# Will this change to a Trainium2 kernel pass its check?

The kernel runs 3 model parts in a row (loftr, wavlm, wan) on the 8 cores of one Trainium2 chip. It is written with Tile and Bass and kept as a source tree under src/, which a build step joins into one file. The check builds it, runs it in the instruction-level simulator with the race detector on, and compares the outputs with a reference. The source before the change passes.

## The change

~~~diff
--- a/src/loftr/config.py
+++ b/src/loftr/config.py
@@ -8,9 +8,10 @@
 FLOOR = 1e-6
 COLUMN_VECTORS = (
     ("loftr_g_a", 6, 128, None), ("loftr_b_a", 6, 128, None),
-    ("loftr_g_m", 6, 128, None), ("loftr_b_m", 6, 128, None), ("loftr_b_mup", 12, 128, None),
+    ("loftr_g_m", 6, 128, None), ("loftr_b_m", 6, 128, None),
 )
 OWN_VECTORS = (("loftr_b_q", 1, 128, own_heads), ("loftr_b_k", 1, 128, own_heads))
-ROW_BIASES = ("b_o", "b_mdown")
+ROW_BIASES = ("b_o", "b_mdown", "b_v", "b_mup")
+N_ROWS = 5
 SHARDS = {}
 
--- a/src/loftr/load.py
+++ b/src/loftr/load.py
@@ -2,7 +2,7 @@
 from src.common.own import own_heads, own_tokens
 from src.common.stream import Load
 from src.common.types import CHUNK, PART
-from src.loftr.config import ROW_BIASES, TILES
+from src.loftr.config import D, N_ROWS, ROW_BIASES, TILES
 LOADS = [
     *(Load(f"loftr.w_{name}", own=128) for name in "kqv"), Load("loftr.w_o"), Load("loftr.w_mup:0"), Load("loftr.w_mup:1"),
     Load("loftr.w_mdown:0", gate="loftr.mix"), Load("loftr.w_mdown:1"),
@@ -18,9 +18,11 @@
 def small(k, batch):
     nc, t = k.nc, k.live
     t["loftr.rows"], t["loftr.causal"] = rows, mask = k.sbuf("loftr.rows"), k.sbuf("loftr.causal")
-    nc.gpsimd.memset(rows[0:3, :], 0.0)
+    nc.gpsimd.memset(rows[0:N_ROWS, :], 0.0)
     for i, name in enumerate(ROW_BIASES):
-        batch.add(rows, rows[i : i + 1, :], k.ins["loftr_" + name].rearrange("(o c) -> o c", o=1))
+        if name != "b_v":
+            src = k.ins["loftr_" + name].rearrange("(o c) -> o c", c=D)
+            batch.add(rows, rows[i : i + src.shape[0], :], src)
     batch.add(mask, mask[:], nc.inline_tensor(causal_table(), name="loftr_causal")[:, :])
     t["loftr.v"] = v = k.sbuf("loftr.v")
     nc.gpsimd.memset(v[:], 1.0)
--- a/src/loftr/mlp.py
+++ b/src/loftr/mlp.py
@@ -1,63 +1,91 @@
 from src.common.exchange import SLOTS, TILE_MAJOR_ROWS, by_token, store
+from src.common.halves import two_parts
 from src.common.linear import accumulate, row_bias
-from src.common.norm import layer_stats, normalize
+from src.common.norm import inverse_root, normalize
+from src.common.pipe import copy
 from src.common.transpose import columns_with_gain, rows_to_columns
 from src.common.types import ACT, ALU, BF16
-from src.loftr.config import D, EPS, ROW_BIASES, TILES, TOKENS
-class Project:
-    def __init__(self, k, name, lhs):
-        self.k, self.name, self.lhs = k, name, lhs
-        self.ps = [k.psum([TOKENS, 384]) for _ in range(2)]
-    def step(self, n, w, first, kt, last):
-        k, lo = self.k, 384 * n
-        pairs = [(self.lhs[:, first + i, :], w[:, i, lo : lo + 384]) for i in range(kt)]
-        if first == 0:
-            pairs.insert(0, row_bias(k, k.live["loftr.rows"], 3, ROW_BIASES.index("b_" + self.name), lo, lo + 384, TOKENS))
-        accumulate(k.nc, self.ps[n][:], pairs, start=first == 0, stop=last)
-    def finish(self, n, out, add):
-        at = slice(384 * n, 384 * n + 384)
-        self.k.nc.vector.tensor_tensor(out[:, at], self.ps[n][:], add[:, at], ALU.add)
+from src.loftr.config import EPS, N_ROWS, ROW_BIASES, TILES, TOKENS
+CHUNKS = (slice(0, 384), slice(384, 768))
+def row_index(name):
+    return ROW_BIASES.index(name)
 def out_projection(k):
+    nc, t = k.nc, k.live
+    w, mix, rows, x = t["loftr.w_o"], t["loftr.mix_in"], t["loftr.rows"], t["loftr.x"]
+    t["loftr.x2_ps"] = banks = [k.psum([TOKENS, 384]) for _ in CHUNKS]
+    for ps, at in zip(banks, CHUNKS):
+        pick, row = row_bias(k, rows, N_ROWS, row_index("b_o"), at.start, at.stop, TOKENS)
+        accumulate(nc, ps[:], [(pick, row), (k.consts.ident[0:TOKENS, 0:TOKENS], x[:, at])], stop=False)
+    start_up(k)
+    raw = k.small("ln80_raw", [TOKENS, 2, nc.vector.BN_STATS_DIM])
+    for n, (ps, at) in enumerate(zip(banks, CHUNKS)):
+        accumulate(nc, ps[:], [(mix[:, i, :], w[:, i, at]) for i in range(6)], start=False)
+        nc.vector.bn_stats(raw[:, n, :], ps[:])
+    mv, rstd, shift = k.small("ln80_mv", [TOKENS, nc.vector.BN_AGGR_DIM]), k.small("ln80_rstd", [TOKENS, 1]), k.small("ln80_shift", [TOKENS, 1])
+    nc.vector.bn_aggr(mv[:], raw[:])
+    inverse_root(k, rstd[:], mv[:, 1:2], EPS)
+    t["loftr.x2n"] = x2n = k.sbuf("loftr.x2n")
+    nc.vector.scalar_tensor_tensor(shift[:], mv[:, 0:1], -1.0, rstd[:], op0=ALU.mult, op1=ALU.mult)
+    nc.scalar.activation(x2n[:, CHUNKS[1]], banks[1][:], ACT.Identity, bias=shift[:], scale=rstd[:])
+    normalize(k, x2n[:, CHUNKS[0]], banks[0][:], mv[:, 0:1], rstd[:])
+def start_up(k):
     t = k.live
-    t["loftr.x2"], t["loftr.x2n"] = x2, x2n = k.sbuf("loftr.x2"), k.sbuf("loftr.x2n")
-    project = Project(k, "o", t["loftr.mix_in"])
-    for n in range(2):
-        project.step(n, t["loftr.w_o"], 0, 6, last=True)
-        project.finish(n, x2, t["loftr.x"])
-    mean, rstd = layer_stats(k, x2, TOKENS, D, EPS, "ln80")
-    normalize(k, x2n[:], x2[:], mean, rstd)
+    t["loftr.up_ps"] = banks = [k.psum([128, 6, TOKENS]) for _ in range(2)]
+    for half, ps in enumerate(banks):
+        column_bias(k, ps, row_index("b_mup") + half)
+def column_bias(k, ps, row):
+    pick = k.consts.ident[0:N_ROWS, row : row + 1].to_broadcast([N_ROWS, TOKENS])
+    for n in range(6):
+        k.nc.tensor.matmul(ps[:, n, :], k.live["loftr.rows"][0:N_ROWS, n * 128 : (n + 1) * 128], pick, start=n == 0, stop=False, skip_group_check=True)
+def residual_parts(k):
+    t = k.live
+    t["loftr.x2_parts"] = high, low = k.sbuf("loftr.x2_high"), k.sbuf("loftr.x2_low")
+    for ps, at in zip(t.pop("loftr.x2_ps"), CHUNKS):
+        two_parts(k, high[:, at], low[:, at], ps[:])
 def up(k):
     nc, t = k.nc, k.live
     h2T, t["loftr.hid"] = k.sbuf("loftr.h2T"), k.sbuf("loftr.hid")
     gain, bias = k.vectors["loftr_g_m"], k.vectors["loftr_b_m"]
     rows_to_columns(k, t["loftr.x2n"], TOKENS, 6, columns_with_gain(k, h2T, gain, bias), per=3)
-    w, bias = [t[f"loftr.w_mup:{i}"] for i in range(2)], k.vectors["loftr_b_mup"]
-    for half in range(2):
-        ps = k.psum([128, 6, TOKENS])
+    residual_parts(k)
+    w = [t[f"loftr.w_mup:{i}"] for i in range(2)]
+    for half, ps in enumerate(t.pop("loftr.up_ps")):
         for n in range(6):
             m = 6 * half + n
-            accumulate(nc, ps[:, n, :], [(w[i // 3][:, i % 3, m * 128 : (m + 1) * 128], h2T[:, i, :]) for i in range(6)])
-        z = k.sbuf("loftr.zh")
-        rows = bias[:, 6 * half : 6 * half + 6].unsqueeze(2).to_broadcast([128, 6, TOKENS])
-        nc.vector.tensor_tensor(z[:], ps[:], rows, ALU.add)
-        nc.scalar.activation(t["loftr.hid"][:, 6 * half : 6 * half + 6, :], z[:], ACT.Gelu_apprx_tanh)
+            for i in range(6):
+                nc.tensor.matmul(ps[:, n, :], w[i // 3][:, i % 3, m * 128 : (m + 1) * 128], h2T[:, i, :], start=False, stop=i == 5, skip_group_check=True)
+        nc.scalar.activation(t["loftr.hid"][:, 6 * half : 6 * half + 6, :], ps[:], ACT.Gelu_apprx_tanh)
+        if half == 0:
+            start_down(k)
+def start_down(k):
+    t = k.live
+    t["loftr.y_ps"] = ps = k.psum([128, 6, TOKENS])
+    column_bias(k, ps, row_index("b_mdown"))
+    for x2 in t["loftr.x2_parts"]:
+        for f in range(6):
+            k.nc.tensor.matmul(ps[:, f, :], x2[:, f * 128 : (f + 1) * 128], k.consts.ident[0:TOKENS, 0:TOKENS], start=False, stop=False, skip_group_check=True)
 def down(k):
     nc, t = k.nc, k.live
-    t["loftr.y"], yT = y, _ = k.sbuf("loftr.y"), k.sbuf("loftr.yT")
-    project = Project(k, "mdown", t["loftr.hid"])
-    for n in range(2):
-        project.step(n, t["loftr.w_mdown:0"], 0, 6, last=False)
-    for n in range(2):
-        project.step(n, t["loftr.w_mdown:1"], 6, 6, last=True)
-        project.finish(n, y, t["loftr.x2"])
-        ps = k.psum([128, 3, TOKENS], BF16)
-        for i in range(3):
-            at = slice(384 * n + i * 128, 384 * n + (i + 1) * 128)
-            nc.tensor.transpose(ps[:, i, :], y[:, at], k.consts.ident[0:TOKENS, 0:TOKENS])
-        of_block = ps[:].rearrange("p k (t j) -> p k j t", j=16)[:, :, :, 0:4]
-        nc.vector.tensor_copy(yT[:, 3 * n : 3 * n + 3, :].rearrange("p k (j t) -> p k j t", j=16), of_block)
+    yT, ps, hid = k.sbuf("loftr.yT"), t["loftr.y_ps"], t["loftr.hid"]
+    of_block = ps[:].rearrange("p k (t j) -> p k j t", j=16)[:, :, :, 0:4]
+    for half in range(2):
+        w = t[f"loftr.w_mdown:{half}"]
+        for f in range(6):
+            for i in range(6):
+                nc.tensor.matmul(ps[:, f, :], w[:, i, f * 128 : (f + 1) * 128], hid[:, 6 * half + i, :], start=False, stop=half == 1 and i == 5, skip_group_check=True)
+    for engine, at in ((nc.scalar, slice(0, 3)), (nc.vector, slice(3, 6))):
+        copy(engine, yT[:, at, :].rearrange("p k (j t) -> p k j t", j=16), of_block[:, at, :, :])
     k.exchange.send(0, SLOTS, yT[:].rearrange("p k t -> p (k t)"))
     k.exchange.wait("wavlm.hT")
+def rows(k):
+    nc, t = k.nc, k.live
+    t["loftr.y"], all_columns, ps = k.sbuf("loftr.y"), k.sbuf("loftr.yT_all"), t.pop("loftr.y_ps")
+    nc.vector.tensor_copy(all_columns[:], ps[:])
+    for n in range(2):
+        turned = k.psum([TOKENS, 384], BF16)
+        for i in range(3):
+            nc.tensor.transpose(turned[:, i * 128 : (i + 1) * 128], all_columns[:, 3 * n + i, :], k.consts.ident)
+        nc.vector.tensor_copy(t["loftr.y"][:, CHUNKS[n]], turned[:])
 def send_output(k):
     k.exchange.send("loftr.y_all", TILE_MAJOR_ROWS, k.live["loftr.y"][:], by_token(k.live["loftr.y_all"], TILES), sizes=dict(t=TILES, j=16))
 def output(k):
--- a/src/loftr/plan.py
+++ b/src/loftr/plan.py
@@ -24,13 +24,14 @@
     Buf("loftr.root", (256,), F32, "loftr.qkv", "loftr.attn", bufs=2),
     Buf("loftr.mix", (8, TOKENS), BF16, "loftr.attn", "loftr.up"),
     Buf("loftr.mix_in", (8, TOKENS), BF16, "start", "loftr.out"),
-    Buf("loftr.x2", (D,), F32, "loftr.out", "loftr.down", rows=TOKENS),
+    Buf("loftr.x2_high", (D,), BF16, "loftr.up", "loftr.up", rows=TOKENS),
+    Buf("loftr.x2_low", (D,), BF16, "loftr.up", "loftr.up", rows=TOKENS),
     Buf("loftr.x2n", (D,), BF16, "loftr.out", "loftr.up", rows=TOKENS),
     Buf("loftr.h2T", (6, TOKENS), BF16, "loftr.up", "loftr.up"),
-    Buf("loftr.zh", (6, TOKENS), F32, "loftr.up", "loftr.up", bufs=2),
     Buf("loftr.hid", (12, TOKENS), BF16, "loftr.up", "loftr.down"),
     Buf("loftr.y", (D,), BF16, "loftr.down", "wan.up", rows=TOKENS),
     Buf("loftr.yT", (6, 64), BF16, "loftr.down", "wavlm.attn"),
+    Buf("loftr.yT_all", (6, TOKENS), BF16, "loftr.down", "loftr.down"),
 ]
 EXCHANGES = {"loftr.mix": ("loftr.mix_in",), "loftr.y": ("wavlm.hT", "wavlm.mix_all")}
 SHARED = {"loftr.y_all": (TILES * PART, D)}
--- a/src/loftr/qkv.py
+++ b/src/loftr/qkv.py
@@ -1,7 +1,7 @@
 from src.common.linear import accumulate, row_bias
 from src.common.norm import inverse_root, normalize
 from src.common.types import ACT, ALU, BF16, PART
-from src.loftr.config import D, EPS
+from src.loftr.config import D, EPS, N_ROWS, ROW_BIASES
 GROUPS = ((0, 2), (2, 4), (4, 5))
 def span(g):
     lo, hi = GROUPS[g]
@@ -68,7 +68,7 @@
                 accumulate(nc, self.ps[g, name], [(t["loftr.w_" + name][:, f, :], self.hT[:, f, span(g)]) for f in range(6)])
         for i in range(lo, hi) if "v" in names else ():
             pairs = [(self.hT[:, f, i * PART : (i + 1) * PART], t["loftr.w_v"][:, f, :]) for f in range(6)]
-            accumulate(nc, self.ps[g, "v"][:, i - lo, :], [row_bias(k, t["loftr.rows"], 3, 2, 0, 128, PART), *pairs])
+            accumulate(nc, self.ps[g, "v"][:, i - lo, :], [row_bias(k, t["loftr.rows"], N_ROWS, ROW_BIASES.index("b_v"), 0, 128, PART), *pairs])
     def exponents(self, g, name):
         nc, ps = self.k.nc, self.ps[g, name]
         self.e[g, name] = e = self.k.sbuf("loftr.e")[:, 0 : ps.shape[1]]
--- a/src/schedule.py
+++ b/src/schedule.py
@@ -30,7 +30,7 @@
     ),
     "loftr.out": (mlp.out_projection, fill(1)),
     "loftr.up": (tables(GELU), mlp.up),
-    "loftr.down": (mlp.down, tables(LOGS), turn_vectors, rope.tables, fill(1)),
+    "loftr.down": (mlp.down, tables(LOGS), mlp.rows, turn_vectors, rope.tables, fill(1)),
     "wavlm.qkv": (
         load("wavlm.w_o", "wavlm.w_up", "wavlm.w_down", "wan.w_mod/a", "wan.w_ck"), wavlm_qkv.qkv,
     ),
~~~

## Review

The diff changes the constant rows in src/loftr/load.py: N_ROWS is 5 and b_v is skipped by its loop. This read asks who writes row index 2 of loftr.rows and what the memset covers.

~~~text
$ cat -n src/loftr/load.py | sed -n '1,60p'
1	from src.common.consts import causal_table
2	from src.common.own import own_heads, own_tokens
3	from src.common.stream import Load
4	from src.common.types import CHUNK, PART
5	from src.loftr.config import ROW_BIASES, TILES
6	LOADS = [
7	    *(Load(f"loftr.w_{name}", own=128) for name in "kqv"), Load("loftr.w_o"), Load("loftr.w_mup:0"), Load("loftr.w_mup:1"),
8	    Load("loftr.w_mdown:0", gate="loftr.mix"), Load("loftr.w_mdown:1"),
9	]
10	def tokens(k):
11	    k.live["loftr.x_all"] = [k.sbuf("loftr.x_all") for _ in range(TILES)]
12	    for i, tile in enumerate(k.live["loftr.x_all"]):
13	        k.nc.sync.dma_start(out=tile[:], in_=k.ins["loftr_x"][PART * i : PART * i + PART, :])
14	def rows(k, batch):
15	    k.live["loftr.x"] = x = k.sbuf("loftr.x")
16	    for i in range(TILES):
17	        batch.add(x, x[CHUNK * i : CHUNK * i + CHUNK, :], k.ins["loftr_x"][own_tokens(k.pids[batch.queue], i), :])
18	def small(k, batch):
19	    nc, t = k.nc, k.live
20	    t["loftr.rows"], t["loftr.causal"] = rows, mask = k.sbuf("loftr.rows"), k.sbuf("loftr.causal")
21	    nc.gpsimd.memset(rows[0:3, :], 0.0)
22	    for i, name in enumerate(ROW_BIASES):
23	        batch.add(rows, rows[i : i + 1, :], k.ins["loftr_" + name].rearrange("(o c) -> o c", o=1))
24	    batch.add(mask, mask[:], nc.inline_tensor(causal_table(), name="loftr_causal")[:, :])
25	    t["loftr.v"] = v = k.sbuf("loftr.v")
26	    nc.gpsimd.memset(v[:], 1.0)
27	def own(k, batch):
28	    rows = k.live["loftr.rows"]
29	    batch.add(rows, rows[2:3, 0:128], k.ins["loftr_b_v"].rearrange("(o c) -> o c", o=1)[:, own_heads(k.pids[batch.queue], 128)])
~~~

Lines 28-29 of src/loftr/load.py write b_v to row 2, columns 0 to 127, and line 21 clears rows through the memset that the diff widens. Next, from the plan hunk: what size, rows and lifetimes do loftr.rows, loftr.x, loftr.w_mup and the new tiles have?

~~~text
$ cat -n src/loftr/plan.py | sed -n '1,60p'
1	from src.common.arena import Buf
2	from src.common.types import BF16, F32, PART
3	from src.loftr.config import D, HIDDEN, TILES, TOKENS
4	BUFS = [
5	    *(Buf(f"loftr.w_{name}", (6, 128), BF16, "start", "loftr.attn") for name in "qkv"),
6	    Buf("loftr.w_o", (6, D), BF16, "start", "loftr.out"),
7	    Buf("loftr.w_mup:0", (3, HIDDEN), BF16, "start", "loftr.up"),
8	    Buf("loftr.w_mup:1", (3, HIDDEN), BF16, "start", "loftr.up"),
9	    Buf("loftr.w_mdown:0", (6, D), BF16, "loftr.attn", "loftr.down"),
10	    Buf("loftr.w_mdown:1", (6, D), BF16, "loftr.attn", "loftr.down"),
11	    Buf("loftr.rows", (D,), BF16, "start", "loftr.down"),
12	    Buf("loftr.causal", (128,), BF16, "start", "loftr.attn"),
13	    Buf("loftr.x_all", (D,), BF16, "start", "loftr.attn", bufs=TILES),
14	    Buf("loftr.x", (D,), BF16, "start", "loftr.out", rows=TOKENS),
15	    Buf("loftr.junk", (D,), BF16, "loftr.qkv", "loftr.qkv"),
16	    Buf("loftr.hT", (6, TILES * PART), BF16, "loftr.qkv", "loftr.attn"),
17	    Buf("loftr.e", (256,), F32, "loftr.qkv", "loftr.attn", bufs=4),
18	    Buf("loftr.qT", (TILES * PART,), BF16, "loftr.qkv", "loftr.attn"),
19	    Buf("loftr.kT", (TILES * PART,), BF16, "loftr.qkv", "loftr.attn"),
20	    Buf("loftr.v", (TILES, 2, 65), BF16, "start", "loftr.attn"),
21	    Buf("loftr.k_rows", (4, 128), BF16, "loftr.qkv", "loftr.attn"),
22	    Buf("loftr.s", (2, TILES, 128), BF16, "loftr.qkv", "loftr.attn"),
23	    Buf("loftr.state", (2, 65), BF16, "loftr.qkv", "loftr.attn", bufs=2),
24	    Buf("loftr.root", (256,), F32, "loftr.qkv", "loftr.attn", bufs=2),
25	    Buf("loftr.mix", (8, TOKENS), BF16, "loftr.attn", "loftr.up"),
26	    Buf("loftr.mix_in", (8, TOKENS), BF16, "start", "loftr.out"),
27	    Buf("loftr.x2", (D,), F32, "loftr.out", "loftr.down", rows=TOKENS),
28	    Buf("loftr.x2n", (D,), BF16, "loftr.out", "loftr.up", rows=TOKENS),
29	    Buf("loftr.h2T", (6, TOKENS), BF16, "loftr.up", "loftr.up"),
30	    Buf("loftr.zh", (6, TOKENS), F32, "loftr.up", "loftr.up", bufs=2),
31	    Buf("loftr.hid", (12, TOKENS), BF16, "loftr.up", "loftr.down"),
32	    Buf("loftr.y", (D,), BF16, "loftr.down", "wan.up", rows=TOKENS),
33	    Buf("loftr.yT", (6, 64), BF16, "loftr.down", "wavlm.attn"),
34	]
35	EXCHANGES = {"loftr.mix": ("loftr.mix_in",), "loftr.y": ("wavlm.hT", "wavlm.mix_all")}
36	SHARED = {"loftr.y_all": (TILES * PART, D)}
~~~

The load lines showed row 2 filled by own. From the k.psum and k.sbuf names in the mlp hunk: where are these allocators, row_bias, two_parts and copy defined, and which lines take psum banks?

~~~text
$ grep -rnE 'def (psum|sbuf|small|row_bias|accumulate|two_parts|copy|rows_to_columns|columns_with_gain|turn_vectors|normalize|inverse_root|tables|fill)\b|psum_pool|tile_pool|class Arena|class Kernel' src
src/wan/cross.py:57:    def copy(self, u):
src/wan/rope.py:4:def tables(k):
src/wan/fold.py:34:def row_bias(k):
src/wan/attention.py:35:    def copy(self, u):
src/wan/load.py:12:def small(k, batch):
src/wavlm/attention.py:29:    def copy(self, u):
src/wavlm/load.py:9:def small(k, batch):
src/schedule.py:93:        tc.psum_pool(name="banks", bufs=1) as psum,
src/common/transpose.py:2:def rows_to_columns(k, rows, tokens, tiles, emit, per=None):
src/common/transpose.py:10:def columns_with_gain(k, out, gain, bias):
src/common/norm.py:2:def inverse_root(k, out, x, eps, scale=1.0):
src/common/norm.py:18:def normalize(k, out, x, mean, rstd, engine=None):
src/common/halves.py:45:def two_parts(k, high, low, x):
src/common/warm.py:10:    def fill(self, ns):
src/common/arena.py:44:class Arena:
src/common/arena.py:51:    def sbuf(self, name, rows=None):
src/common/arena.py:56:    def psum(self, shape, dtype=F32, kind="one"):
src/common/pipe.py:2:def copy(engine, out, ps):
src/common/consts.py:15:def tables():
src/common/steps.py:6:def fill(us):
src/common/steps.py:8:def tables(set_name):
src/common/steps.py:31:def turn_vectors(k):
src/common/linear.py:1:def accumulate(nc, out, pairs, start=True, stop=True):
src/common/linear.py:8:def row_bias(k, rows_tile, n_rows, row, lo, hi, tokens):
src/common/kernel.py:13:class Kernel:
src/common/kernel.py:30:    def small(self, name, shape, dtype=F32):
src/loftr/load.py:18:def small(k, batch):
src/loftr/qkv.py:37:    def normalize(self, i):
~~~

The plan gives loftr.rows one row set until loftr.down and the new parts only loftr.up; the grep puts psum at src/common/arena.py:56. Open hazards: PSUM rotation under x2_ps, up_ps and y_ps, SBUF overlap, column vectors, float32 reads by the tensor engine. How does the arena place memory and rotate banks?

~~~text
$ cat -n src/common/arena.py | sed -n '1,66p'
1	import re
2	from dataclasses import dataclass
3	from src.common.stages import at
4	from src.common.types import F32, PART
5	SBUF_BYTES = 209_000
6	BANK = 2048
7	@dataclass(frozen=True)
8	class Buf:
9	    name: str
10	    shape: tuple
11	    dtype: object
12	    first: str
13	    last: str
14	    bufs: int = 1
15	    rows: int = PART
16	    @property
17	    def bytes(self):
18	        n = 4 if self.dtype == F32 else 2
19	        for d in self.shape:
20	            n *= d
21	        return -(-n // 32) * 32
22	    def meets(self, other):
23	        return at(self.first) <= at(other.last) and at(other.first) <= at(self.last)
24	def place(bufs):
25	    placed = []
26	    for b in sorted(bufs, key=lambda b: (-b.bytes * b.bufs, b.name)):
27	        size, low = b.bytes * b.bufs, 0
28	        for start, end, _ in sorted((s, e, o.name) for s, e, o in placed if b.meets(o)):
29	            if start - low >= size:
30	                break
31	            low = max(low, end)
32	        placed.append((low, low + size, b))
33	    top = max(e for _, e, _ in placed)
34	    assert top <= SBUF_BYTES, f"the plan needs {top} bytes of a partition"
35	    return {b.name: s for s, _, b in placed}, top
36	class Live(dict):
37	    def __init__(self, bufs):
38	        super().__init__()
39	        self.bufs, self.stage = bufs, "start"
40	    def __getitem__(self, name):
41	        b = self.bufs.get(name)
42	        assert b is None or at(b.first) <= at(self.stage) <= at(b.last), f"{name} in {self.stage}: planned for {b.first} ... {b.last}"
43	        return super().__getitem__(name)
44	class Arena:
45	    def __init__(self, tc, pool, psum, bufs):
46	        self.tc, self.pool, self.banks = tc, pool, psum
47	        self.bufs = {b.name: b for b in bufs}
48	        assert len(self.bufs) == len(bufs), "two buffers of one name"
49	        self.offsets, self.top = place(bufs)
50	        self.live = Live(self.bufs)
51	    def sbuf(self, name, rows=None):
52	        b = self.bufs[name]
53	        assert at(b.first) <= at(self.live.stage) <= at(b.last), f"{name} taken in {self.live.stage}: planned for {b.first} ... {b.last}"
54	        shape = [rows or b.rows, *b.shape]
55	        return self.pool.tile(shape, b.dtype, name=re.sub(r"\W", "_", name), tag=name, bufs=b.bufs, offset=self.offsets[name])
56	    def psum(self, shape, dtype=F32, kind="one"):
57	        return self.banks.tile(shape, dtype, name="ps_" + kind, tag=kind, **KINDS[kind])
58	KINDS = {
59	    "one": dict(offset=0, bufs=7), "five": dict(offset=0, bufs=5), "sums": dict(offset=5 * BANK, bufs=2),
60	    "warm": dict(offset=7 * BANK, bufs=1),
61	}
~~~

The definition grep names src/schedule.py:93 as the place of the psum pool, and the schedule hunk inserts mlp.rows before turn_vectors. What runs in each step, in which order, and what holds banks?

~~~text
$ cat -n src/schedule.py | sed -n '1,80p'
1	from concourse import mybir
2	from src.common import consts, vectors, warm
3	from src.common.kernel import Kernel
4	from src.common.stages import STAGES
5	from src.common.steps import arrived, batch, close, fetched, fill, ident, load, opened, other_tables, step, tables, turn_vectors, vectors_of
6	from src.loftr import attention, load as loftr_load, mlp, plan as loftr_plan
7	from src.wan import attention as wan_attention, cross, enter, fold, load as wan_load, memory, mlp as wan_mlp, mod
8	from src.wan import out as wan_out, plan as wan_plan, qkv as wan_qkv, rope
9	from src.wavlm import attention as wavlm_attention, load as wavlm_load, mlp as wavlm_mlp, out as wavlm_out
10	from src.wavlm import plan as wavlm_plan, qkv as wavlm_qkv
11	PLAN = [*consts.BUFS, *warm.BUFS, *vectors.BUFS, *loftr_plan.BUFS, *wavlm_plan.BUFS, *wan_plan.BUFS]
12	LOADS = [*loftr_load.LOADS, *wavlm_load.LOADS, *wan_load.LOADS]
13	EXCHANGES = {**loftr_plan.EXCHANGES, **wavlm_plan.EXCHANGES, **wan_plan.EXCHANGES}
14	SHARED = {**loftr_plan.SHARED, **wavlm_plan.SHARED, **wan_plan.SHARED}
15	ORDERED = {getattr(mybir.EngineType, e) for e in ("SP", "PE", "DVE", "Activation", "Pool")}
16	LOGS, EXPS, GELU = "natural_log_exp_and_others", "exp_and_others", "gelu_apprx_tanh_and_others"
17	WORK = {
18	    "start": (
19	        loftr_load.tokens, tables(LOGS), batch("first", "scalar", ident, vectors_of("first"), loftr_load.small),
20	        load("loftr.w_k"), batch("own", "sync", vectors_of("own"), loftr_load.own), load("loftr.w_q", "loftr.w_v", "loftr.w_o"),
21	        batch("rows", "sync", loftr_load.rows), load("loftr.w_mup:0", "loftr.w_mup:1"),
22	        batch("later", "sync", vectors_of("later"), wavlm_load.small, wan_load.small),
23	        opened("loftr.mix"), fill(2.8),
24	    ),
25	    "loftr.qkv": (attention.heads,),
26	    "loftr.attn": (
27	        attention.attend, load("loftr.w_mdown:0", "loftr.w_mdown:1", "wavlm.w_q", "wavlm.w_k", "wavlm.w_v"),
28	        batch("tables", "sync", other_tables, wan_load.angles, wavlm_load.positions),
29	        opened("loftr.y"), fill(1.4),
30	    ),
31	    "loftr.out": (mlp.out_projection, fill(1)),
32	    "loftr.up": (tables(GELU), mlp.up),
33	    "loftr.down": (mlp.down, tables(LOGS), turn_vectors, rope.tables, fill(1)),
34	    "wavlm.qkv": (
35	        load("wavlm.w_o", "wavlm.w_up", "wavlm.w_down", "wan.w_mod/a", "wan.w_ck"), wavlm_qkv.qkv,
36	    ),
37	    "wavlm.attn": (
38	        wavlm_attention.attend, batch("memory", "sync", wan_load.memory, gate="wavlm.mix_all"), load("wan.w_cv"),
39	        opened("wavlm.h2"), wavlm_load.gains, fill(1),
40	    ),
41	    "wavlm.out": (wavlm_out.out_projection,),
42	    "wavlm.gather": (
43	        wavlm_out.gather_rows, arrived("wavlm.h2T"),
44	        tables(EXPS), mod.silu, memory.columns, wavlm_out.residual_rows, load("wan.w_k", "wan.w_q", "wan.w_mod:0/b"), step(mod.modulation, "a"),
45	        step(mod.send, "a"), memory.values, tables(GELU), fill(1.5),
46	    ),
47	    "wavlm.mlp": (wavlm_mlp.mlp, close, opened("wan.x"), tables(LOGS)),
48	    "wan.mod": (memory.keys, load("wan.w_v", "wan.w_mod:1/b", "wan.w_o|0"), fill(1.4)),
49	    "wan.memory": (),
50	    "wavlm.reduce": (step(wavlm_mlp.reduce, fold.gain_and_bias), step(fold.scaled, "k")),
51	    "wavlm.end": (),
52	    "wan.x": (enter.enter,),
53	    "wan.values": (
54	        step(fold.weights, "k"), step(fold.weights, "q"), load("wan.w_o|1", "wan.w_o|2"), fold.column_biases, step(mod.modulation, "b"), step(fold.weights, "v"), fold.row_bias,
55	        fill(2.4),
56	    ),
57	    "wan.qk": (
58	        wan_qkv.rows_copy, step(wan_qkv.project, "k", 0), step(wan_qkv.project, "k", 1), step(wan_qkv.stats, "k"), step(rope.turn, "k", 0),
59	        step(rope.send_stats, "stat_k", "cstat"),
60	        step(wan_qkv.project, "q", 0), step(rope.turn, "k", 1), step(wan_qkv.project, "q", 1), step(wan_qkv.stats, "q"), step(rope.turn, "q", 0),
61	        step(rope.send_stats, "stat_q"), arrived("wan.stat_k_all", "wan.cstat_all", "wan.stat_q_all"),
62	        load("wan.w_o|3", "wan.w_cq|0", "wan.w_cq|2", "wan.w_cq|1"), enter.residual,
63	    ),
64	    "wan.v": (
65	        step(rope.turn, "q", 1), step(wan_qkv.values, (0, 1, 2)), rope.key_scale, memory.key_roots, step(rope.scale_key, 0),
66	        step(rope.scale_key, 1),
67	    ),
68	    "wan.rope": (rope.query_scale, mod.send_late),
69	    "wan.attn": (wan_attention.attend,),
70	    "wan.gates": (
71	        arrived("wan.cv_hbm", "wan.ck_hbm"), load("wan.w_cq|3"), memory.fetch, close,
72	        load("wan.w_co|0", "wan.w_co|2", "wan.w_co|1", "wan.w_co|3", "wan.w_up|0", "wan.w_up|2", "wan.w_up|1", "wan.w_up|3"),
73	        opened("wan.h2"), fill(3), mod.gate2, step(mod.gain, 4),
74	    ),
75	    "wan.out": (wan_out.out_projection,),
76	    "wan.queries": (cross.queries,),
77	    "wan.cross": (cross.cross,),
78	    "wan.crossout": (wan_out.cross_out,),
79	    "wan.gather": (
80	        wan_out.gather_rows, close, fetched("wan.h2a", "wan.h2b"), load("wan.w_down"),
~~~

The definition grep places rows_to_columns and columns_with_gain in src/common/transpose.py, both used inside up in the mlp hunk. How many PSUM allocations do they make and does any operation reset a bank?

~~~text
$ cat -n src/common/transpose.py | sed -n '1,25p'
1	from src.common.types import ACT, ALU, BF16
2	def rows_to_columns(k, rows, tokens, tiles, emit, per=None):
3	    per = per or tiles
4	    for lo in range(0, tiles, per):
5	        n = min(per, tiles - lo)
6	        ps = k.psum([128, n, tokens], BF16)
7	        for i in range(n):
8	            k.nc.tensor.transpose(ps[:, i, :], rows[:, (lo + i) * 128 : (lo + i + 1) * 128], k.consts.ident[0:tokens, 0:tokens])
9	        emit(lo, ps)
10	def columns_with_gain(k, out, gain, bias):
11	    def emit(lo, ps):
12	        n = ps.shape[1]
13	        for i in range(n):
14	            at = slice(lo + i, lo + i + 1)
15	            if lo // n % 2:
16	                k.nc.scalar.activation(out[:, lo + i, :], ps[:, i, :], ACT.Identity, bias=bias[:, at], scale=gain[:, at])
17	            else:
18	                k.nc.vector.tensor_scalar(out[:, lo + i, :], ps[:, i, :], gain[:, at], bias[:, at], op0=ALU.mult, op1=ALU.add)
19	    return emit
~~~

The schedule hunk names fill, tables and turn_vectors, which the definition grep places in src/common/steps.py. Which PSUM does each take while x2_ps, up_ps and y_ps live, and what does turn_vectors expect of the shortened COLUMN_VECTORS?

~~~text
$ cat -n src/common/steps.py | sed -n '1,50p'
1	from src.common import exchange
2	def load(*names):
3	    return lambda k: k.stream.issue(*names)
4	def opened(name, stream=None):
5	    return lambda k: k.exchange.open(name, stream)
6	def fill(us):
7	    return lambda k: k.warm.fill(int(us * 1000))
8	def tables(set_name):
9	    return lambda k: k.nc.scalar.preload_act_table_set(set_name)
10	def batch(name, queue, *adders, gate=""):
11	    def issue(k):
12	        b = k.batch(getattr(k.nc, queue), name)
13	        for add in adders:
14	            add(k, b)
15	        b.issue(gate)
16	    return issue
17	def step(work, *args):
18	    return lambda k: work(k, *args)
19	def close(k):
20	    k.exchange.close()
21	def arrived(*names):
22	    return lambda k: k.exchange.wait(*names)
23	def fetched(*names):
24	    return lambda k: [exchange.fetch(k, name) for name in names]
25	def ident(k, b):
26	    k.consts.add_first(b)
27	def other_tables(k, b):
28	    k.consts.add_later(b)
29	def vectors_of(bank):
30	    return lambda k, b: k.vectors.add(bank, b)
31	def turn_vectors(k):
32	    k.vectors.turn("later")
~~~

The config hunk removes loftr_b_mup from the column vectors, and src/common/vectors.py is where such a list would likely be loaded. How are the vectors packed and does any offset depend on their count?

~~~text
$ cat -n src/common/vectors.py | sed -n '1,55p'
1	from src.common.arena import Buf
2	from src.common.types import BF16, F32
3	from src.loftr.config import COLUMN_VECTORS as LOFTR
4	from src.loftr.config import OWN_VECTORS
5	from src.wan.config import COLUMN_VECTORS as WAN
6	from src.wavlm.config import COLUMN_VECTORS as WAVLM
7	BANKS = {"first": LOFTR, "own": OWN_VECTORS, "later": WAVLM + WAN}
8	SIZES = {name: sum(e[1] for e in entries) for name, entries in BANKS.items()}
9	BUFS = [
10	    Buf("vec.rows_first", (128,), BF16, "start", "loftr.qkv"),
11	    Buf("vec.rows_own", (128,), BF16, "start", "loftr.qkv"),
12	    Buf("vec.rows_later", (128,), BF16, "start", "loftr.down"),
13	    Buf("vec.cols_first", (SIZES["first"],), F32, "start", "loftr.up"),
14	    Buf("vec.cols_own", (SIZES["own"],), F32, "start", "loftr.up"),
15	    Buf("vec.cols_later", (SIZES["later"],), F32, "start", "wan.end"),
16	]
17	class Vectors:
18	    def __init__(self, k):
19	        self.k, self.at, self.banks = k, {}, {}
20	    def add(self, bank, batch):
21	        k = self.k
22	        self.banks[bank] = rows, cols = k.sbuf("vec.rows_" + bank), k.sbuf("vec.cols_" + bank)
23	        k.nc.vector.memset(rows[:], 0.0)
24	        at = 0
25	        for name, n, width, own in BANKS[bank]:
26	            src = k.ins[name]
27	            if len(src.shape) == 2:
28	                src = src.rearrange("o c -> (o c)")
29	            src = src.rearrange("(r p) -> r p", p=width)
30	            if own:
31	                src = src[own(k.pids[batch.queue], n), :]
32	            batch.add(rows, rows[at : at + n, 0:width], src)
33	            while name in self.at:
34	                name += "+"
35	            self.at[name] = (cols, at, n)
36	            at += n
37	    def turn(self, bank):
38	        nc, (rows, cols) = self.k.nc, self.banks.pop(bank)
39	        ps = self.k.psum([128, 128], BF16)
40	        nc.tensor.transpose(ps[:], rows[:], self.k.consts.ident)
41	        nc.vector.tensor_copy(cols[:], ps[:, 0 : SIZES[bank]])
42	    def tile(self, name):
43	        return self.at[name][0]
44	    def __getitem__(self, name):
45	        cols, at, n = self.at[name]
46	        return cols[:, at : at + n]
~~~

Line 59 of src/common/arena.py and lines 4-6 of src/common/transpose.py were read: seven rotating banks, and one bank per rows_to_columns group. Order from the mlp hunk is x2_ps 2, up_ps 2, transposes 2, y_ps 1, exactly 7. Still open: do the docs say what start=True clears, and how start=False then treats the other columns of a bank?

~~~text
$ grep -rnE 'zero.?region|pending.?zero|skip_group_check|start=True|start flag' docs
(library or docs, not printed)
~~~

docs/trainium-docs/memories/02-psum.md, pointed to by the grep at 154-169, says a start=True matmul clears the written bits of its whole bank on the partition quadrants it writes, and that later groups on disjoint columns there overwrite first; column_bias starts at n=0 alone. The residual split in the mlp hunk remains open: which engines, tiles and reads does two_parts use?

~~~text
$ cat -n src/common/halves.py | sed -n '1,60p'
1	from src.common.norm import inverse_root
2	from src.common.types import ALU, BF16
3	from src.common.warm import NS
4	ROWS = 64
5	HALVES = ((0, slice(0, 64)), (1, slice(64, 128)))
6	def bias(k, ps, pick, row, stop=False):
7	    for h, p in HALVES:
8	        k.nc.tensor.matmul(ps[p, :], pick, row(h), start=True, stop=stop)
9	def project(k, ps, lhs, rhs, stop=True):
10	    for i, left in enumerate(lhs):
11	        for h, p in HALVES:
12	            k.nc.tensor.matmul(ps[p, :], left, rhs(i, h), start=False, stop=stop and i == len(lhs) - 1)
13	def stats(k, chunks, eps, name, meanwhile=lambda k: None):
14	    nc = k.nc
15	    raw = k.small(name + "_raw", [128, len(chunks), nc.vector.BN_STATS_DIM])
16	    for i, chunk in enumerate(chunks):
17	        nc.vector.bn_stats(raw[:, i, :], chunk)
18	    both = k.small(name + "_mv", [128, 2])
19	    nc.vector.bn_aggr(both[:], raw[:])
20	    nc.vector.scalar_tensor_tensor(both[:, 1:2], both[:, 0:1], both[:, 0:1], both[:, 1:2], op0=ALU.mult, op1=ALU.add)
21	    ps = k.psum([128, 2])
22	    k.warm.fill(3 * NS)
23	    nc.tensor.matmul(ps[:], k.consts.pair_mean, both[:], start=True, stop=True)
24	    k.warm.fill(4 * NS)
25	    meanwhile(k)
26	    mean, var, rstd = (k.small(name + end, [128, 1]) for end in ("_mean", "_var", "_rstd"))
27	    nc.vector.tensor_copy(mean[:], ps[:, 0:1])
28	    nc.vector.scalar_tensor_tensor(var[:], mean[:], mean[:], ps[:, 1:2], op0=ALU.mult, op1=ALU.subtract)
29	    inverse_root(k, rstd[:], var[:], eps, scale=-1.0)
30	    return mean[:], rstd[:]
31	def turn(k, rows, tiles):
32	    ps = k.psum([128, tiles, 128], BF16)
33	    for i in range(tiles):
34	        k.nc.tensor.transpose(ps[:, i, :], rows[:, i * 128 : (i + 1) * 128], k.consts.ident)
35	    return ps
36	def by_half(ap):
37	    return ap.rearrange("p j (h t) -> p j h t", h=2)
38	def spread(columns, tiles, lo=0, n=None):
39	    n = n or tiles
40	    view = columns.rearrange("p (h j) -> p j h", h=2)[:, lo : lo + n, :]
41	    return view.unsqueeze(3).to_broadcast([128, n, 2, ROWS])
42	def scale_rows(k, out, x, mean, rstd, gain, bias, tmp):
43	    k.nc.vector.scalar_tensor_tensor(tmp, x, mean, gain, op0=ALU.subtract, op1=ALU.mult)
44	    k.nc.vector.scalar_tensor_tensor(out, tmp, rstd, bias, op0=ALU.mult, op1=ALU.add)
45	def two_parts(k, high, low, x):
46	    k.nc.vector.tensor_copy(high, x)
47	    return k.nc.vector.tensor_tensor(low, x, high, ALU.subtract)
~~~

The load hunk adds to a batch made by k.batch (src/common/steps.py:12), and the mlp hunk goes through k.small, which the grep put in src/common/kernel.py with the Kernel class. How is small memory reused, and how are batched copies tied to the tile and its memset?

~~~text
$ cat -n src/common/kernel.py | sed -n '1,75p'
1	from src.common.arena import Arena
2	from src.common.consts import Consts
3	from src.common.exchange import Exchange
4	from src.common.pipe import Pipe
5	from src.common.stream import Batch, Stream
6	from src.common.types import F32
7	from src.common.vectors import Vectors
8	from src.common.warm import Warm
9	class Pids(dict):
10	    def __missing__(self, queue):
11	        self[queue] = queue.partition_id()
12	        return self[queue]
13	class Kernel:
14	    def __init__(self, tc, ins, outs, pool, psum, scratch, bufs, loads, exchanges, shared):
15	        self.tc, self.nc, self.ins, self.outs = tc, tc.nc, ins, outs
16	        self.arena = Arena(tc, pool, psum, bufs)
17	        self.scratch = scratch
18	        self.sbuf, self.psum = self.arena.sbuf, self.arena.psum
19	        self.live = self.arena.live
20	        self.pids = Pids()
21	        self.exchange = Exchange(self, exchanges, shared)
22	        self.stream = Stream(self, loads)
23	        self.vectors = Vectors(self)
24	        self.consts = Consts(self)
25	        self.warm = Warm(self)
26	        self._pipe_sets = []
27	    @property
28	    def pid(self):
29	        return self.pids[self.nc.sync]
30	    def small(self, name, shape, dtype=F32):
31	        return self.scratch.tile(shape, dtype, name=name, tag=name)
32	    def mark(self, name, instruction):
33	        self.exchange.sent[name] = instruction
34	        return instruction
35	    def pipe_semaphores(self):
36	        if not self._pipe_sets:
37	            self._pipe_sets = [[self.tc.alloc_semaphore(f"pipe{i}_{e}") for e in ("pe", "dve", "act")] for i in range(Pipe.SETS)]
38	        self._pipe_sets.append(self._pipe_sets.pop(0))
39	        return self._pipe_sets[-1]
40	    def batch(self, queue, name):
41	        return Batch(self, queue, name)
~~~

halves.py lines 46-47 make two vector operations without PSUM allocation; kernel.py line 5 places Batch in src/common/stream.py. The two copies of the ROW_BIASES loop become three, with b_mup two rows high. Does Batch count or size its copies, and what orders the memset and readers of loftr.rows?

~~~text
$ cat -n src/common/stream.py | sed -n '1,80p'
1	import re
2	from dataclasses import dataclass
3	from src.common.order import after
4	from src.common.own import own_heads, own_share
5	from src.common.types import PART
6	RING = 8
7	PIECE = 1536
8	@dataclass(frozen=True)
9	class Load:
10	    buf: str
11	    own: int = 0
12	    share: tuple = ()
13	    rows: int = PART
14	    gate: str = ""
15	class Batch:
16	    def __init__(self, k, queue, name):
17	        self.k, self.queue, self.name, self.items, self.tiles = k, queue, name, [], []
18	    def add(self, tile, out, src):
19	        self.items.append((out, src))
20	        if not any(tile is t for t in self.tiles):
21	            self.tiles.append(tile)
22	    def issue(self, gate=""):
23	        k = self.k
24	        sem = k.tc.alloc_semaphore("batch_" + self.name)
25	        with k.tc.tile_critical(name="batch_" + self.name, done={(sem, 16 * len(self.items)): self.tiles}) as section:
26	            for out, src in self.items:
27	                self.queue.dma_start(out=out, in_=src).then_inc(sem, 16)
28	        if gate:
29	            after(k.tc, section, k.exchange.sent[gate], "the exchange has the DMA engines to itself")
30	class Stream:
31	    def __init__(self, k, loads):
32	        self.k, self.loads, self.count = k, {load.buf: load for load in loads}, 0
33	        self.ring = [k.tc.alloc_semaphore(f"stream{i}") for i in range(RING)]
34	    def issue(self, *names):
35	        for name in names:
36	            self._issue(self.loads.pop(name))
37	    def _issue(self, load):
38	        k = self.k
39	        sem, self.count = self.ring[self.count % RING], self.count + 1
40	        k.live[load.buf] = tile = k.sbuf(load.buf)
41	        name, kind, part = re.fullmatch(r"([^/:|]+)([:|]?)(\d?)(?:/.*)?", load.buf).groups()
42	        src = k.ins[name.replace(".", "_")].rearrange("(k p) n -> p k n", p=load.rows)
43	        if load.share:
44	            src = src[:, :, own_share(k.pid, *load.share)]
45	        if load.own:
46	            src = src[:, :, own_heads(k.pid, load.own)]
47	        if kind:
48	            n = src.shape[1] // {":": 2, "|": 4}[kind]
49	            src = src[:, n * int(part) : n * (int(part) + 1), :]
50	        n = -(-src.shape[2] // PIECE)
51	        width = src.shape[2] // n
52	        with k.tc.tile_critical(name="load_" + re.sub(r"\W", "_", load.buf), done={(sem, 16 * n): [tile]}) as section:
53	            for lo in range(0, n * width, width):
54	                at = slice(lo, lo + width)
55	                k.nc.sync.dma_start(out=tile[0 : load.rows, :, at], in_=src[:, :, at]).then_inc(sem, 16)
56	        if load.gate:
57	            after(k.tc, section, k.exchange.sent[load.gate], "the exchange has the DMA engines to itself")
~~~

stream.py line 25 waits for 16 times len(self.items), so the count follows the merged b_mup copy. Not read: the Tile scheduler's ordering of matmuls to disjoint columns, the exchange, and the byte offsets that place assigns. Does the check show any of these failing?

## Verdict

1. The change sums x2 in PSUM, splits it into the bf16 tiles x2_high and x2_low in up, adds biases and residual by matmul, accumulates down in columns, and turns y back in mlp.rows.
2. Bias rows: the memset covers rows 0-4. ROW_BIASES gives b_o 0, b_mdown 1, b_v 2, b_mup 3-4; load.py:29 still fills row 2. stream.py:25 computes its wait from len(items) and names the tile, so the count follows the new copies.
3. Vectors: vectors.py:8 derives SIZES and lines 24-36 the offsets from the list; removing the last loftr entry moves no other.
4. Banks: arena.py:59 rotates seven. x2_ps takes 2, up_ps 2, transpose.py:4-6 takes 2 for per=3, y_ps 1: seven. The next two tiles go to rows, and by then residual_parts has read x2_ps, so banks are free for them. Closed for these; warm has bank 7 (line 60).
5. Start flags: column_bias starts at n=0 alone. The PSUM page says this clears the bank's bits on the quadrants written, so other columns overwrite first, then add. This needs n=0 to run before the others; ORDERED in schedule.py:15 names PE, likely keeping program order. Weighs most, open.
6. SBUF: arena.py:22-32 separates tiles whose stages meet; x2_high and x2_low are used in up, yT_all in down, rows lasts to down. Offsets were not computed.
7. The exchange wait stands before rows, but the send precedes both; exchange.py was not read, so open, likely harmless. Likely outcome: the kernel passes.

Forecast: passes.

## The check

~~~text
tile_stack_loftr_wavlm_wan.py: 47 modules, 2091 lines
Relative error of output 0 in the simulator: 3.004e-03
Relative error of output 1 in the simulator: 8.283e-03
Relative error of output 2 in the simulator: 7.935e-03
1 passed
~~~

## What the pass rests on

The run passed, with errors of 3.004e-03 to 8.283e-03, which leaves the start flags in column_bias as the central choice. Where in src/ is column_bias written and called, and which other lines of src/loftr/mlp.py set a start flag?

~~~text
$ grep -rnE 'column_bias|start=' src/loftr
src/loftr/mlp.py:22:        accumulate(nc, ps[:], [(mix[:, i, :], w[:, i, at]) for i in range(6)], start=False)
src/loftr/mlp.py:35:        column_bias(k, ps, row_index("b_mup") + half)
src/loftr/mlp.py:36:def column_bias(k, ps, row):
src/loftr/mlp.py:39:        k.nc.tensor.matmul(ps[:, n, :], k.live["loftr.rows"][0:N_ROWS, n * 128 : (n + 1) * 128], pick, start=n == 0, stop=False, skip_group_check=True)
src/loftr/mlp.py:56:                nc.tensor.matmul(ps[:, n, :], w[i // 3][:, i % 3, m * 128 : (m + 1) * 128], h2T[:, i, :], start=False, stop=i == 5, skip_group_check=True)
src/loftr/mlp.py:63:    column_bias(k, ps, row_index("b_mdown"))
src/loftr/mlp.py:66:            k.nc.tensor.matmul(ps[:, f, :], x2[:, f * 128 : (f + 1) * 128], k.consts.ident[0:TOKENS, 0:TOKENS], start=False, stop=False, skip_group_check=True)
src/loftr/mlp.py:75:                nc.tensor.matmul(ps[:, f, :], w[:, i, f * 128 : (f + 1) * 128], hid[:, 6 * half + i, :], start=False, stop=half == 1 and i == 5, skip_group_check=True)
src/loftr/attention.py:19:                nc.tensor.matmul(banks[h][:, i - lo, :], self.keys[p, tile(i)], self.q[p, tile(i)], start=True, stop=True)
src/loftr/attention.py:37:                k.nc.tensor.matmul(ps[p, first - lo :, :], self.rows[:, j, p], v, start=j == 0, stop=j == hi - 2, skip_group_check=True)
src/loftr/attention.py:48:                nc.tensor.matmul(mix[p, i - lo, :], self.v[:, i, h, 0:64], s, start=i == lo, **flags)
src/loftr/attention.py:49:                nc.tensor.matmul(total[p, i - lo, :], k.consts.ones[:, 0:64], s, start=False, **flags)
src/loftr/attention.py:51:                q, flags = self.q[p, tile(i)], dict(start=False, stop=True, skip_group_check=True)
~~~

The failure of a lost bias depends on the sizes of b_mup and b_mdown, which no printed line gives. Does the reference show how the inputs are made and what tolerance applies?

~~~text
$ cat -n reference.py | sed -n '1,80p'
1	"""3 layers in a row; each one after the first takes a block of the output before it, and every output is returned.
2	1. LoFTR-style linear attention on 640 positions.
3	2. One WavLM-base layer on 512 positions.
4	3. One Wan2.1-1.3B layer on 512 positions, attending to 256 source positions.
5	"""
6	import jax
7	import jax.numpy as jnp
8	kernel_name = 'stack_loftr_wavlm_wan'
9	
10	def _draw(key, shape, scale, shift):
11	    return (shift + scale * jax.random.normal(key, shape, jnp.float32)).astype(jnp.bfloat16)
12	
13	def _angles(first, count, width, base):
14	    steps = base ** (-jnp.arange(0, width, 2, dtype=jnp.float32) / width)
15	    return jnp.arange(first, first + count, dtype=jnp.float32)[:, None] * steps[None, :]
16	
17	def setup_inputs():
18	    ks = jax.random.split(jax.random.key(0), 67)
19	    return {'loftr_x': _draw(ks[0], (640, 768), 1.0, 0.0), 'loftr_g_a': _draw(ks[1], (768,), 0.1, 1.0), 'loftr_b_a': _draw(ks[2], (768,), 0.1, 0.0), 'loftr_w_q': _draw(ks[3], (768, 768), 0.036084, 0.0), 'loftr_b_q': _draw(ks[4], (768,), 0.1, 0.0), 'loftr_w_k': _draw(ks[5], (768, 768), 0.036084, 0.0), 'loftr_b_k': _draw(ks[6], (768,), 0.1, 0.0), 'loftr_w_v': _draw(ks[7], (768, 768), 0.036084, 0.0), 'loftr_b_v': _draw(ks[8], (768,), 0.1, 0.0), 'loftr_w_o': _draw(ks[9], (768, 768), 0.216506, 0.0), 'loftr_b_o': _draw(ks[10], (768,), 0.1, 0.0), 'loftr_g_m': _draw(ks[11], (768,), 0.1, 1.0), 'loftr_b_m': _draw(ks[12], (768,), 0.1, 0.0), 'loftr_w_mup': _draw(ks[13], (768, 1536), 0.036084, 0.0), 'loftr_b_mup': _draw(ks[14], (1536,), 0.1, 0.0), 'loftr_w_mdown': _draw(ks[15], (1536, 768), 0.025516, 0.0), 'loftr_b_mdown': _draw(ks[16], (768,), 0.1, 0.0), 'wavlm_w_q': _draw(ks[19], (768, 768), 0.0
20	
21	def _ln(v, gain, bias, eps):
22	    c = v - jnp.mean(v, axis=-1, keepdims=True)
23	    return c * jax.lax.rsqrt(jnp.mean(c * c, axis=-1, keepdims=True) + eps) * gain + bias
24	
25	def _rms(v, gain, eps):
26	    return v * jax.lax.rsqrt(jnp.mean(v * v, axis=-1, keepdims=True) + eps) * gain
27	
28	def _turn_wan(v, cos, sin):
29	    n = cos.shape[-1]
30	    even, odd, rest = (v[..., 0:2 * n:2].copy(), v[..., 1:2 * n:2].copy(), v[..., 2 * n:].copy())
31	    both = jnp.stack([even * cos - odd * sin, odd * cos + even * sin], axis=-1)
32	    return jnp.concatenate([both.reshape(*v.shape[:-1], 2 * n), rest], axis=-1)
33	
34	def _loftr(x, g_a, b_a, w_q, b_q, w_k, b_k, w_v, b_v, w_o, b_o, g_m, b_m, w_mup, b_mup, w_mdown, b_mdown):
35	    x, g_a, b_a, w_q, b_q, w_k, b_k, w_v, b_v, w_o, b_o, g_m, b_m, w_mup, b_mup, w_mdown, b_mdown = (a.astype(jnp.float32) for a in (x, g_a, b_a, w_q, b_q, w_k, b_k, w_v, b_v, w_o, b_o, g_m, b_m, w_mup, b_mup, w_mdown, b_mdown))
36	    h = _ln(x, g_a, b_a, 1e-05)
37	    q = (jax.nn.elu(h @ w_q + b_q) + 1.0).reshape(640, 12, 64)
38	    k = (jax.nn.elu(h @ w_k + b_k) + 1.0).reshape(640, 12, 64)
39	    val = (h @ w_v + b_v).reshape(640, 12, 64)
40	    s = jnp.tril(jnp.einsum('the,rhe->htr', q, k))
41	    mix = jnp.einsum('htr,rhe->the', s, val) / (jnp.sum(s, axis=-1).T[:, :, None] + 1e-06)
42	    x = x + mix.reshape(640, 768) @ w_o + b_o
43	    h = _ln(x, g_m, b_m, 1e-05)
44	    pre = h @ w_mup + b_mup
45	    hid = jax.nn.gelu(pre, approximate=True)
46	    y = hid @ w_mdown + b_mdown
47	    x = x + y
48	    return x.astype(jnp.bfloat16)
49	
50	def _wavlm(x, w_q, b_q, w_k, b_k, w_v, b_v, pos_bias, w_o, b_o, g_a, b_a, w_up, b_up, w_down, b_down, g_m, b_m):
51	    x, w_q, b_q, w_k, b_k, w_v, b_v, pos_bias, w_o, b_o, g_a, b_a, w_up, b_up, w_down, b_down, g_m, b_m = (a.astype(jnp.float32) for a in (x, w_q, b_q, w_k, b_k, w_v, b_v, pos_bias, w_o, b_o, g_a, b_a, w_up, b_up, w_down, b_down, g_m, b_m))
52	    q = (x @ w_q + b_q).reshape(512, 12, 1, 64)
53	    k = (x @ w_k + b_k).reshape(512, 12, 64)
54	    val = (x @ w_v + b_v).reshape(512, 12, 64)
55	    s = jnp.einsum('tkge,rke->kgtr', q, k) * 0.125
56	    s = s + pos_bias[:, jnp.arange(512)[None, :] - jnp.arange(512)[:, None] + 511].reshape(12, 1, 512, 512)
57	    gap = jnp.arange(512)[:, None] - jnp.arange(512)[None, :]
58	    s = jnp.where(jnp.arange(512)[:, None] // 256 == jnp.arange(512)[None, :] // 256, s, -jnp.inf)
59	    mix = jnp.einsum('kgtr,rke->tkge', jax.nn.softmax(s, axis=-1), val).reshape(512, 768)
60	    y = mix @ w_o + b_o
61	    x = _ln(x + y, g_a, b_a, 1e-05)
62	    pre = x @ w_up + b_up
63	    hid = jax.nn.gelu(pre, approximate=True)
64	    y = hid @ w_down + b_down
65	    x = _ln(x + y, g_m, b_m, 1e-05)
66	    return x.astype(jnp.bfloat16)
67	
68	def _wan(x, mem, cond, w_mod, b_mod, w_q, b_q, w_k, b_k, w_v, b_v, g_qn, g_kn, w_o, b_o, w_cq, b_cq, w_ck, b_ck, w_cv, b_cv, g_cqn, g_ckn, w_co, b_co, w_up, b_up, w_down, b_down, cos, sin):
69	    x, mem, cond, w_mod, b_mod, w_q, b_q, w_k, b_k, w_v, b_v, g_qn, g_kn, w_o, b_o, w_cq, b_cq, w_ck, b_ck, w_cv, b_cv, g_cqn, g_ckn, w_co, b_co, w_up, b_up, w_down, b_down, cos, sin = (a.astype(jnp.float32) for a in (x, mem, cond, w_mod, b_mod, w_q, b_q, w_k, b_k, w_v, b_v, g_qn, g_kn, w_o, b_o, w_cq, b_cq, w_ck, b_ck, w_cv, b_cv, g_cqn, g_ckn, w_co, b_co, w_up, b_up, w_down, b_down, cos, sin))
70	    mod = (jax.nn.silu(cond) @ w_mod + b_mod).reshape(6, 1536)
71	    h = _ln(x, 1.0 + mod[1], mod[0], 1e-06)
72	    q = (h @ w_q + b_q).reshape(512, 12, 1, 128)
73	    k = (h @ w_k + b_k).reshape(512, 12, 128)
74	    val = (h @ w_v + b_v).reshape(512, 12, 128)
75	    q = _rms(q.reshape(512, -1), g_qn, 1e-06).reshape(q.shape)
76	    k = _rms(k.reshape(512, -1), g_kn, 1e-06).reshape(k.shape)
77	    q = _turn_wan(q, cos[:, None, None, :], sin[:, None, None, :])
78	    k = _turn_wan(k, cos[:, None, :], sin[:, None, :])
79	    s = jnp.einsum('tkge,rke->kgtr', q, k) * 0.088388348
80	    mix = jnp.einsum('kgtr,rke->tkge', jax.nn.softmax(s, axis=-1), val).reshape(512, 1536)
~~~

The start grep shows column_bias at src/loftr/mlp.py:36-39, called at lines 35 and 63, with start=n == 0; reference.py line 19 draws b_mup and b_mdown with scale 0.1. Does setting the start flag on all six columns lose those biases?

The expression start=n == 0 at src/loftr/mlp.py:39 clears the written bits of a bank once, before any of its six column blocks holds data. With start=True on each block, every later start clears the bits of the blocks before it. The next start=False matmul then overwrites blocks 0 to 4 instead of adding, so five of six blocks of b_mup and b_mdown are lost. The group check is skipped there, so the kernel should build, run to the end and fail on the comparison with the reference as wrong values.

~~~diff
--- a/src/loftr/mlp.py
+++ b/src/loftr/mlp.py
@@ -36,7 +36,7 @@
 def column_bias(k, ps, row):
     pick = k.consts.ident[0:N_ROWS, row : row + 1].to_broadcast([N_ROWS, TOKENS])
     for n in range(6):
-        k.nc.tensor.matmul(ps[:, n, :], k.live["loftr.rows"][0:N_ROWS, n * 128 : (n + 1) * 128], pick, start=n == 0, stop=False, skip_group_check=True)
+        k.nc.tensor.matmul(ps[:, n, :], k.live["loftr.rows"][0:N_ROWS, n * 128 : (n + 1) * 128], pick, start=True, stop=False, skip_group_check=True)
 def residual_parts(k):
     t = k.live
     t["loftr.x2_parts"] = high, low = k.sbuf("loftr.x2_high"), k.sbuf("loftr.x2_low")
~~~

Wrong values: the run ends without a race or deadlock, and output 0 misses the reference by a relative error of likely several percent, against 3.004e-03 before.

~~~text
tile_stack_loftr_wavlm_wan.py: 47 modules, 2091 lines
Relative error of output 0 in the simulator: 6.776e-02
Relative error of output 1 in the simulator: 1.020e-01
Relative error of output 2 in the simulator: 9.739e-02
E   AssertionError: relative error 6.775970e-02 > 2e-2 in output 0
E   assert 0.06775970482111038 < 0.02
1 failed
~~~

## Why

In src/loftr/mlp.py, column_bias writes six bias blocks into each up_ps and y_ps bank with start only at n == 0; later matmuls there use start=False and add to the biases. By docs/trainium-docs/memories/02-psum.md, start=True clears the written bits, not the data, of the whole 2 KiB bank on the 32-partition quadrants written, and a start=False matmul overwrites where the bit is clear. With start=True on all six blocks, output 0 missed by 6.776e-02, against 3.004e-03 before. That run changed b_mup and b_mdown together, so neither is isolated; bank rotation and SBUF placement were not varied. In these runs, one start for six bias blocks sharing a bank held, while a start on every block, all issued before the adding matmuls, gave wrong values.

Read before the verdict: src/loftr/load.py:1-60, src/loftr/plan.py:1-60, src/common/arena.py:1-66, src/schedule.py:1-80, src/common/transpose.py:1-25, src/common/steps.py:1-50, src/common/vectors.py:1-55, src/common/halves.py:1-60, src/common/kernel.py:1-75, src/common/stream.py:1-80.
